# Will this change to a Trainium2 kernel pass its check?

The kernel runs 3 model parts in a row (internlm, longf, tinymoe) on the 8 cores of one Trainium2 chip. It is written with Tile and Bass and kept as a source tree under src/, which a build step joins into one file. The check builds it, runs it in the instruction-level simulator with the race detector on, and compares the outputs with a reference. The source before the change passes.

## The change

~~~diff
--- a/src/internlm/config.py
+++ b/src/internlm/config.py
@@ -13,12 +13,7 @@
 CHUNKS = 2
 ANGLE_PARTS = (range(1), range(1, TILES))
 READ = 768
-NEAR_COLUMNS = READ // 8
 FAR_COLUMNS = (WIDTH - READ) // 8
-BOTH = FAR_COLUMNS + NEAR_COLUMNS
-PACK = TILES * FAR_COLUMNS + NEAR_COLUMNS
 OWN = (TILES - 1) * ROWS
-BANK_OWNERS = 3
-def spot(i):
-    return slice(BOTH + (i - 1) * FAR_COLUMNS, BOTH + i * FAR_COLUMNS) if i else slice(0, BOTH)
+SPOT = 32
 
--- a/src/internlm/loads.py
+++ b/src/internlm/loads.py
@@ -1,7 +1,7 @@
 import concourse.bass as bass
 from src.common.stream import Load
 from src.common.types import P
-from src.internlm.config import ANGLE_PARTS, CHUNKS, READ, ROWS, STEPS, TILES, WEIGHTS
+from src.internlm.config import ANGLE_PARTS, CHUNKS, FAR_COLUMNS, QUERIES, READ, ROWS, STEPS, TILES, WEIGHTS
 def projection_loads(k, plan, c, weights):
     size = STEPS // CHUNKS
     for w in weights:
@@ -25,8 +25,13 @@
     yield from angle_loads(k, plan, 1)
     yield from x[3:]
 def output_loads(k, plan, core):
-    yield Load(plan.w_o, plan.w_o[:], k.ins["internlm_w_o"][:, :].rearrange("(g p) n -> p g n", p=P))
-    for i in range(1, TILES):
-        mine = plan.x_rows[(i - 1) * ROWS : i * ROWS, :]
+    w = k.ins["internlm_w_o"]
+    heads = w[bass.ds(core * (QUERIES * P), QUERIES * P), 0:READ].rearrange("(g p) n -> p g n", p=P)
+    yield Load(plan.w_near, plan.w_near[:], heads)
+    for i in range(TILES):
+        mine = plan.x_rows[i * ROWS : (i + 1) * ROWS, :]
         yield Load(plan.x_rows, mine, k.ins["internlm_x"][bass.ds(core * ROWS + i * P, ROWS), 0:READ])
+def far_loads(k, plan, core):
+    src = k.ins["internlm_w_o"][:, bass.ds(core * FAR_COLUMNS + READ, FAR_COLUMNS)].rearrange("(r g p) n -> p r g n", g=QUERIES, p=P)
+    yield Load(plan.w_far, plan.w_far[:], src, "gpsimd")
 
--- a/src/internlm/output.py
+++ b/src/internlm/output.py
@@ -1,64 +1,55 @@
 from src.common import rows
 from src.common.evac import copy
 from src.common.first import on_first
-from src.common.norms import add_parts
 from src.common.pe import chain
-from src.common.types import ALU, CORES, ENGINE, F32, P
-from src.internlm.config import BANK_OWNERS, BOTH, FAR_COLUMNS, NEAR_COLUMNS, OWN, QUERIES, READ, ROWS, TILES, spot
+from src.common.types import CORES, ENGINE, F32, P
+from src.internlm.config import FAR_COLUMNS, OWN, QUERIES, READ, ROWS, SPOT, TILES
 HALVES = rows.columns(0, READ, READ // 2)
-FAR, FIRST = slice(0, FAR_COLUMNS), slice(FAR_COLUMNS, BOTH)
-def share(k, banks, plan, i, columns):
-    bank = banks.take("share", [P, columns.stop - columns.start], F32)
-    chain(k.nc, bank[:], [(plan.mixed[i][:, g, :], plan.w_o[:, g, columns]) for g in range(QUERIES)])
-    return bank[:]
 def near_part(k, link, plan, i, engines=("act", "dve")):
     part = plan.near_part.take()
     for columns, engine in zip(HALVES, engines):
-        copy(k.nc, engine, part[:, columns], share(k, k.parts, plan, i, columns))
+        bank = k.parts.take("share", [P, READ // 2], F32)
+        chain(k.nc, bank[:], [(plan.mixed[i][:, g, :], plan.w_near[:, g, columns]) for g in range(QUERIES)])
+        copy(k.nc, engine, part[:, columns], bank[:])
     rows.scatter(link, plan.near_parts[i][:], part[:])
+def own_rows(plan, i):
+    return plan.y_rows[(i - 1) * SPOT : (i - 1) * SPOT + ROWS, :] if i else plan.y_first[:]
+def sum_rows(k, plan, i):
+    out, spot = own_rows(plan, i), slice((i - 1) * SPOT, (i - 1) * SPOT + ROWS) if i else slice(0, ROWS)
+    mine = k.consts.ident[: OWN + ROWS, i * ROWS : (i + 1) * ROWS]
+    for columns, engine in zip(HALVES, ("act", "dve")):
+        bank = k.flips.take("sums", [P, READ // 2], F32)[spot, :]
+        chain(k.nc, bank, [(mine, plan.x_rows[:, columns]), (k.consts.owners(), plan.near_parts[i][:, columns])])
+        copy(k.nc, engine, out[:, columns], bank)
 def near_sum(k, link, plan, i):
-    mine = k.consts.ident[:OWN, (i - 1) * ROWS : i * ROWS]
-    for columns, engine in zip(HALVES, ("act", "dve")):
-        bank = k.flips.take("sums", [ROWS, READ // 2], F32)
-        pairs = [(mine, plan.x_rows[:, columns]), (k.consts.owners(), plan.near_parts[i][:, columns])]
-        chain(k.nc, bank[:], pairs)
-        copy(k.nc, engine, plan.y_rows[i][:, columns], bank[:])
-    rows.gather(link, plan.y_near[i][:], plan.y_rows[i][:])
-def by_owners(columns, width, count):
-    for first in range(0, CORES, count):
-        owners = slice(first, min(first + count, CORES))
-        yield owners, slice(columns + owners.start * width, columns + owners.stop * width)
-def far_part(k, link, plan, i, engines=("act", "dve")):
-    part, n = plan.far_part.take(), 0
-    part = part[:] if i == 0 else part[:, :, FAR]
-    for width, first, count, mine in ((FAR_COLUMNS, READ, BANK_OWNERS, FAR), (NEAR_COLUMNS, 0, CORES // 2, FIRST))[: 2 if i == 0 else 1]:
-        for owners, columns in by_owners(first, width, count):
-            bank = share(k, k.parts if i == 1 else k.far, plan, i, columns)
-            copy(k.nc, engines[n % len(engines)], part[:, owners, mine], bank.rearrange("t (s c) -> t s c", c=width))
-            n += 1
-    link.scatter(plan.far_parts[i][:], part, "R t S c -> S t R c")
-def far_sum(k, plan, i):
-    out = plan.y_far[:, spot(i)]
-    add_parts(k.nc, out, plan.far_parts[i][:])
-    k.nc.vector.tensor_tensor(out, out, plan.x_far[:, spot(i)], ALU.add)
+    sum_rows(k, plan, i)
+    rows.gather(link, plan.y_near[i][:], own_rows(plan, i))
+def gather_heads(link, plan, i):
+    link.gather(plan.mix_all[i][:], plan.mixed[i][:], "R e g t -> S e R g t")
+def own_far(plan, i):
+    return plan.y_far[:, i * FAR_COLUMNS : (i + 1) * FAR_COLUMNS]
+def project_far(k, plan, i):
+    out = k.far.take("far", [P, FAR_COLUMNS], F32)
+    heads = [(plan.mix_all[i][:, r, g, :], plan.w_far[:, r, g, :]) for r in range(CORES) for g in range(QUERIES)]
+    chain(k.nc, out[:], [(k.consts.ident[:], own_far(plan, i)), *heads])
+    copy(k.nc, "act", own_far(plan, i), out[:])
 def send_far(link, plan):
-    plan.landed = link.to_first([plan.far[:, :, :]], [(lambda rank: plan.far[rank, :, :], plan.y_far[:])])
+    pairs = [(lambda rank: plan.far[rank, :, :], plan.y_far[:]), (lambda rank: plan.first[rank, :, :], plan.y_first[:])]
+    plan.landed = link.to_first([plan.far[:, :, :], plan.first[:, :, :]], pairs)
 def store_near(k, plan, tiles):
     def store():
         for i in tiles:
             k.nc.sync.dma_start(out=k.outs[0][i * P : (i + 1) * P, 0:READ], in_=plan.y_near[i][:])
     on_first(k.tc, store)
 def store_far(k, link, plan):
-    out, far = k.outs[0], plan.far[1:, :, :].rearrange("r p c -> p r c")
-    def others(rows, first, width):
-        return rows[:, first + width : first + CORES * width].rearrange("t (r c) -> t r c", c=width)
+    out, far, queue = k.outs[0], plan.far[1:, :, :].rearrange("r p c -> p r c"), k.nc.sync
     def store():
-        queue = k.nc.sync
+        own = plan.y_far[:].rearrange("p (i c) -> p i c", i=TILES)
+        queue.dma_start(out=out[:, READ : READ + FAR_COLUMNS].rearrange("(i p) c -> p i c", p=P), in_=own)
+        queue.dma_start(out=out[0:ROWS, 0:READ], in_=plan.y_first[:])
+        queue.dma_start(out=out[ROWS:P, 0:READ].rearrange("(r t) c -> r t c", t=ROWS), in_=plan.first[1:, :, :])
         for i in range(TILES):
-            tile = out[i * P : (i + 1) * P, :]
-            at = spot(i).start
-            for first, width, at in ((READ, FAR_COLUMNS, at), (0, NEAR_COLUMNS, at + FAR_COLUMNS))[: 1 if i else 2]:
-                queue.dma_start(out=tile[:, first : first + width], in_=plan.y_far[:, at : at + width])
-                queue.dma_start(out=others(tile, first, width), in_=far[:, :, at : at + width])
+            others = out[i * P : (i + 1) * P, READ + FAR_COLUMNS :].rearrange("t (r c) -> t r c", c=FAR_COLUMNS)
+            queue.dma_start(out=others, in_=far[:, :, i * FAR_COLUMNS : (i + 1) * FAR_COLUMNS])
     link.collect([plan.landed], store, ENGINE.SP)
 
--- a/src/internlm/plan.py
+++ b/src/internlm/plan.py
@@ -3,12 +3,10 @@
 from src.common.types import BF16, CORES, F32, P
 from src.internlm.config import (
     ANGLE_PARTS,
-    BOTH,
     CHUNKS,
     FAR_COLUMNS,
     HEAD,
     OWN,
-    PACK,
     QUERIES,
     READ,
     ROWS,
@@ -29,24 +27,26 @@
                 name, width = WEIGHTS[w]
                 self.w[c][w] = s.take(name, [P, STEPS // CHUNKS, width], BF16, "load-attn2")
         self.xT = Ring(a, "xT", [P, STEPS, P], BF16, A, 2, "attn1")
-        s = k.area(GATHERED, D + 36_864)
-        self.near_parts = {i: s.take("near_parts", [P, READ], BF16, "load-attn2") for i in tiles if i}
-        self.far_parts = [s.take("far_parts", [P, CORES, FAR_COLUMNS if i else BOTH], BF16, "load-crit2") for i in tiles]
-        self.w_o = s.take("w_o", [P, QUERIES, WIDTH], BF16, "load-crit2")
+        self.mix_all = [a.sbuf("mix_all", [P, CORES, QUERIES, P], BF16, GATHERED + 4096 * i, "load-crit2") for i in tiles]
+        s = k.area(D + 28_672, D + 36_864)
+        self.w_far = s.take("w_far", [P, CORES, QUERIES, FAR_COLUMNS], BF16, "load-crit2")
+        self.w_near = s.take("w_near", [P, QUERIES, READ], BF16, "load-crit2")
         s = k.area(Y_ALL, Y_ALL + 20_480)
         self.y_near = {i: s.take("y_near", [P, READ], BF16, "load-attn2") for i in tiles if i}
-        self.y_rows = {i: s.take("y_rows", [ROWS, READ], BF16, "attn1-ffn2") for i in tiles if i}
-        self.x_rows = s.take("x_rows", [OWN, READ], BF16, "load-attn2")
-        self.x_far = s.take("x_far", [P, PACK], BF16, "load-moe")
-        self.y_far = s.take("y_far", [P, PACK], BF16, "crit2-moe")
-        self.far = k.nc.dram_tensor("far", [CORES, P, PACK], BF16)
+        self.near_parts = {i: s.take("near_parts", [P, READ], BF16, "load-attn2") for i in tiles if i}
+        self.near_part = s.ring("near_part", [P, READ], BF16, 2, "attn1-attn2")
+        self.x_rows = s.take("x_rows", [OWN + ROWS, READ], BF16, "load-moe")
+        self.y_rows = s.take("y_rows", [P, READ], BF16, "attn1-ffn2")
+        self.y_far = s.take("y_far", [P, TILES * FAR_COLUMNS], BF16, "load-moe")
+        self.far = k.nc.dram_tensor("far", [CORES, P, TILES * FAR_COLUMNS], BF16)
+        self.first = k.nc.dram_tensor("first", [CORES, ROWS, READ], BF16)
+        self.near_parts[0] = a.sbuf("first_parts", [P, READ], BF16, GATHERED + 16_384, "moe")
+        self.y_first = a.sbuf("y_first", [ROWS, READ], BF16, GATHERED + 17_920, "moe")
         self.first_xT = a.sbuf("first_xT", [P, STEPS, P], BF16, A + 8192, "attn1-attn2")
-        self.near_part = s.ring("near_part", [P, READ], BF16, 2, "attn1-attn2")
         self.junk = Ring(a, "junk", [P, WIDTH], BF16, A + 24_576, 1, "load-attn1")
         self.xg = Ring(a, "xg", [P, WIDTH], BF16, A + 28_672, 2, "load-attn1")
         self.gain = a.sbuf("gain", [P, WIDTH], BF16, B + 25_600, "load-attn1")
         self.gain_row = a.sbuf("gain_row", [1, WIDTH], BF16, B + 29_696, "load")
-        self.far_part = Ring(a, "far_part", [P, CORES, BOTH], BF16, B + 25_600, 2, "proj1-attn2")
         s = k.area(WORK, WORK_END)
         self.angles = [
             [s.take(name, [P, len(part), HEAD // 2], BF16, "load-attn1") for name in ("cos", "sin")] for part in ANGLE_PARTS
--- a/src/internlm/tokens.py
+++ b/src/internlm/tokens.py
@@ -3,7 +3,7 @@
 from src.common.norms import inverse_root, mean_square
 from src.common.pe import flip
 from src.common.types import ALU, BF16, F32, P
-from src.internlm.config import EPS, FAR_COLUMNS, NEAR_COLUMNS, READ, STEPS, WIDTH, spot
+from src.internlm.config import EPS, FAR_COLUMNS, READ, STEPS, WIDTH
 HALF = STEPS // 2
 def spread_gain(k, plan):
     size = WIDTH // 4
@@ -25,10 +25,8 @@
     roots(k, plan, i, core)
 def roots(k, plan, i, core):
     inverse_root(k.nc, plan.root[:, i : i + 1], plan.mean_square[:, i : i + 1], EPS, k.consts.half[:])
-    mine = plan.x_far[:, spot(i)]
-    k.nc.gpsimd.tensor_copy(mine[:, :FAR_COLUMNS], plan.x[i][:, bass.ds(core * FAR_COLUMNS + READ, FAR_COLUMNS)])
-    if i == 0:
-        k.nc.gpsimd.tensor_copy(mine[:, FAR_COLUMNS:], plan.x[i][:, bass.ds(core * NEAR_COLUMNS, NEAR_COLUMNS)])
+    mine = plan.y_far[:, i * FAR_COLUMNS : (i + 1) * FAR_COLUMNS]
+    k.nc.gpsimd.tensor_copy(mine, plan.x[i][:, bass.ds(core * FAR_COLUMNS + READ, FAR_COLUMNS)])
 def flip_tokens(k, plan, i):
     xT = plan.flipped[i] = plan.xT.take() if i else plan.first_xT
     blocks = plan.scaled[i][:].rearrange("t (p s) -> t s p", s=STEPS)
--- a/src/longf/loads.py
+++ b/src/longf/loads.py
@@ -1,6 +1,7 @@
 import concourse.bass as bass
 from src.common.stream import Load
 from src.common.types import P
+from src.internlm.output import own_rows
 from src.longf.config import FIRST_TILE, HALF, HEAD, HEADS, NORMS, OWN, ROW_DOWN, ROW_NORMS, ROW_O, ROW_QKV, ROWS_A_TILE, TILES, WORKERS
 HEAD_COLUMNS = HEADS * HEAD
 def by_step(src):
@@ -27,6 +28,6 @@
     for j in range(TILES):
         for h in range(2):
             at = h * OWN + j * ROWS_A_TILE
-            rows = before.y_rows[FIRST_TILE + j][:, h * HALF : (h + 1) * HALF]
+            rows = own_rows(before, FIRST_TILE + j)[:, h * HALF : (h + 1) * HALF]
             k.nc.sync.dma_start(out=plan.x_own[at : at + ROWS_A_TILE, :], in_=rows)
 
--- a/src/longf/plan.py
+++ b/src/longf/plan.py
@@ -60,11 +60,10 @@
         self.y = s.take("y2", [P, HALF], BF16, "ffn2-out")
         s = k.area(WEIGHTS2 + 4608, WEIGHTS2 + 13_824)
         self.part = [s.take("part2", [P, CORES, STEPS // 2, OWN], BF16, "moe") for _ in range(2)]
-        s = k.area(GATHERED, GATHERED + 6144)
+        s = k.area(GATHERED + 4096, GATHERED + 16_384)
         self.midT_all = s.take("mid2T_all", [P, CORES, STEPS, OWN], BF16, "ffn2")
-        s = k.area(D + 34_816, D + 36_864)
+        self.parts = [s.take("parts2", [P, CORES, STEPS // 2 * OWN], BF16, "ffn2") for _ in range(2)]
+        s = k.area(GATHERED + 19_456, GATHERED + 20_480)
         self.x_own = s.take("x2_own", [P, HALF], BF16, "ffn2")
         self.eighth = s.take("b_down_eighth", [P, STEPS], F32, "ffn2")
-        s = k.area(D + 28_672, D + 36_864)
-        self.parts = [s.take("parts2", [P, CORES, STEPS // 2 * OWN], BF16, "ffn2") for _ in range(2)]
 
--- a/src/main.py
+++ b/src/main.py
@@ -5,7 +5,7 @@
     columns = ("internlm_w_q", "internlm_w_k", "internlm_w_v", "longf_w_up", "tinymoe_gates")
     experts = ("tinymoe_w_gate", "tinymoe_w_up", "tinymoe_w_down")
     spec = {name: (None, EIGHT) for name in columns} | {name: (EIGHT, None, None) for name in experts}
-    return spec | {"internlm_w_o": (EIGHT, None), "longf_b_up": (EIGHT,), "longf_w_down": (EIGHT, None)}
+    return spec | {"longf_b_up": (EIGHT,), "longf_w_down": (EIGHT, None)}
 def tile_stack_internlm_longf_tinymoe_kernel(tc, ins, outs):
     with ExitStack() as stack:
         run(tc, ins, outs, stack)
--- a/src/schedule.py
+++ b/src/schedule.py
@@ -9,6 +9,7 @@
 from src.internlm import output as output1
 from src.internlm import qkv as qkv1
 from src.internlm import tokens as tokens1
+from src.internlm.config import TILES as TILES1
 from src.internlm.plan import Plan as Plan1
 from src.longf import attention as attention2
 from src.longf import loads as loads2
@@ -23,7 +24,7 @@
 from src.tinymoe import tokens as tokens3
 from src.tinymoe.pipeline import Pipeline
 from src.tinymoe.plan import Plan as Plan3
-LATER_SENDS = 8
+LATER_SENDS = 9
 class Schedule:
     def __init__(self, k):
         self.k = k
@@ -44,7 +45,8 @@
         self.load(loads1.first_loads(self.k, self.one))
         self.core, self.pool_core = self.k.nc.sync.partition_id(), self.k.nc.gpsimd.partition_id()
         one, two = self.one, self.two
-        arrivals = (*one.near_parts.values(), *one.y_near.values(), *one.far_parts, two.near_mix_all, two.near_parts, two.near_out_rows)
+        near = [t for i in range(1, TILES1) for t in (one.near_parts[i], one.y_near[i])]
+        arrivals = (*near, *one.mix_all, two.near_mix_all, two.near_parts, two.near_out_rows)
         self.connect([t[:] for t in arrivals], len(arrivals), spare=LATER_SENDS)
     def internlm(self):
         k, p = self.k, self.one
@@ -58,6 +60,7 @@
             qkv1.project(k, p, i, c, (0,), (i, c) == (0, 0), c == 1)
         return {
             "load_w_o": lambda: self.load(loads1.output_loads(k, p, self.core)),
+            "load_far": lambda: self.load(loads1.far_loads(k, p, self.pool_core)),
             "stats": lambda i: tokens1.statistics(k, p, i, self.pool_core),
             "square": lambda i, half: tokens1.square_half(k, p, i, half),
             "add_squares": lambda i: tokens1.add_squares(k, p, i, self.pool_core),
@@ -83,8 +86,9 @@
             "mix": lambda i: attention1.mix_values(k, p, i),
             "near_part": lambda i, *engines: output1.near_part(k, self.link, p, i, engines or ("act", "dve")),
             "near_sum": lambda i: output1.near_sum(k, self.link, p, i),
-            "far_part": lambda i, *engines: output1.far_part(k, self.link, p, i, engines or ("act", "dve")),
-            "far_sum": lambda i: output1.far_sum(k, p, i),
+            "heads": lambda i: output1.gather_heads(self.link, p, i),
+            "far_out": lambda i: output1.project_far(k, p, i),
+            "first_sum": lambda: output1.sum_rows(k, p, 0),
             "send_far": lambda: output1.send_far(self.link, p),
             "store_near": lambda *tiles: output1.store_near(k, p, tiles),
             "store_far": lambda: output1.store_far(k, self.link, p),
@@ -92,9 +96,10 @@
     def longf(self):
         k, p = self.k, self.two
         def own_links():
-            self.connect([t[:] for t in (p.mix_all, p.midT_all, *p.parts)], 4, "own")
+            self.connect([t[:] for t in (p.mix_all, p.midT_all, *p.parts, self.one.near_parts[0])], 5, "own")
         def last_links():
-            self.connect([p.midT_all[:], self.three.parts[:], self.three.y_all[:], self.one.far[:, :, :]], 4, "last")
+            arrivals = (p.midT_all[:], self.three.parts[:], self.three.y_all[:], self.one.far[:, :, :], self.one.first[:, :, :])
+            self.connect(arrivals, 4, "last")
         group = attention2.near_group()
         tile = attention2.tile_group
         near_steps = (
--- a/src/score.py
+++ b/src/score.py
@@ -31,8 +31,10 @@
 mix = step("mix")
 near_part = step("near_part")
 near_sum = step("near_sum")
-far_part = step("far_part")
-far_sum = step("far_sum")
+heads = step("heads")
+far_out = step("far_out")
+first_sum = step("first_sum")
+load_far = step("load_far")
 send_far = step("send_far")
 store_near = step("store_near")
 store_far = step("store_far")
@@ -75,34 +77,36 @@
 load_lower = step("load_lower")
 INTERNLM = (
     spread_gain(), wake(20), scale(0), flip(0), stats(0), load_w_o(), load_biases(), load_rows(), load_lift(1, 0),
-    kv(0, 0), scale(1), flip(1), stats(1), kv(0, 1), raise_key(), turn_key(), scale(2), load_heads(),
+    kv(0, 0), scale(1), flip(1), stats(1), kv(0, 1), raise_key(), turn_key(), scale(2), load_heads(), load_far(),
     kv(1, 0), kv(1, 1), flip_key(), flip(2), stats(2), q(1, 0), q(1, 1), scale(3), raise_heads(1), turn(1), kv(2, 0),
     flip(3), stats(3), kv(2, 1), flip_heads(1), q(2, 0), score(1), begin_weights(1), q(2, 1), raise_heads(2), end_weights(1), turn(2),
     kv(3, 0), late_consts(), kv(3, 1), flip_weights(1), scale(4), q(3, 0), flip_heads(2), mix(1), q(3, 1), raise_heads(3),
-    score(2), begin_weights(2), turn(3), near_part(1, "act", "act"), square(4, 0), flip(4), flip_heads(3), end_weights(2), score(3), near_consts(),
-    flip_weights(2, "act", "act"), begin_weights(3), kv(4, 0), mix(2), kv(4, 1), end_weights(3), flip_weights(3), near_part(2), square(4, 1), add_squares(4), mix(3), q(4, 0),
-    near_part(3), q(4, 1), raise_heads(4), turn(4),
+    score(2), begin_weights(2), turn(3), near_part(1, "act", "act"), square(4, 0), flip(4), flip_heads(3), end_weights(2), score(3),
+    near_consts(), flip_weights(2, "act", "act"), begin_weights(3), kv(4, 0), mix(2), kv(4, 1), end_weights(3), flip_weights(3), near_part(2),
+    square(4, 1), add_squares(4), mix(3), q(4, 0), near_part(3), q(4, 1), raise_heads(4), turn(4),
 )
 CROSSING = (
-    near_sum(1), wake(8), near_sum(2), wake(8), near_sum(3), mark_sent(1), load_lift(1, 1, after=1), load_lift(0, 1),
+    near_sum(1), q(0, 0), near_sum(2), q(0, 1), raise_query(), near_sum(3), heads(1), heads(2), mark_sent(1), load_lift(1, 1, after=1),
+    load_lift(0, 1),
     flip_heads(4), score(4), flip2(0), begin_weights(4), project2(0), flip2(1), flip_heads2(0), project2(1), flip_heads2(1), flip2(2),
     project2(2), flip_heads2(2),
 )
 LONGF = (
-    near_attend(0), near_attend(1), end_weights(4), near(0), flip_weights(4), near_attend(2), mix(4), near_attend(3), mark_sent(2),
+    near_attend(0), near_attend(1), near(0), wake(10), near_attend(2), near_attend(3), heads(3), mark_sent(2),
     load_lift(0, 0, after=2), load_lower(0), load_small(),
-    near_part(4), q(0, 0), q(0, 1), flip_rows(), raise_query(), turn_query(), weigh2(0),
-    near(1), flip_query(), near(2), far_part(1, "act"), near(3), near(4), wake(4), near(5), near(6), near_sum(4),
-    weigh2(1), score(0), wake(8),
-    near(7), mark_sent(3), load_lift(2, 1, after=3), load_lift(2, 0), begin_weights(0), far_part(2), end_weights(0), flip2(3), project2(3),
-    flip_weights(0), flip_heads2(3), mix(0), far_part(3), widen_gain(),
+    end_weights(4), flip_weights(4), flip_rows(), mix(4), wake(8),
+    near(1), near_part(4, "act", "act"), far_out(1), near(2), near(3), near(4), wake(4), near(5), near(6), heads(4),
+    near_sum(4), turn_query(), flip_query(), weigh2(0), wake(8),
+    near(7), mark_sent(3), load_lift(2, 1, after=3), load_lift(2, 0), far_out(2), flip2(3), project2(3), weigh2(1), flip_heads2(3),
+    score(0), far_out(3), widen_gain(),
 )
 TINYMOE = (
-    flip3(), flip_weights2(0), mix2(0), weigh2(2), flip_weights2(1), lift(0, 0), mix2(1), lift(0, 1), far_part(4), far_part(0), load_own(), links(0),
-    flip_weights2(2), weigh2(3), mix2(2), lift(0, 2), lift(0, 3), flip_weights2(3), mix2(3), own(0), load_lower(1), load_lift(3),
-    load_lower(2), lift(1, 0), scales(), far_sum(1), lift(1, 1), lift(1, 2), factors(), gate(0), lift(1, 3), gate(1), far_sum(2),
-    spread_norm(0), spread_norm(1), lower(0), far_sum(3), lift(2, 0), lift(2, 1), own(1), lift(2, 2), lift(2, 3), own(2), mark_sent(6),
-    load_lift(4, after=6), load_lower(3), load_lower(4), far_sum(4), gate(2), lower(1), far_sum(0), expert(3), own_lift(0), own_lift(1), own_lift(2),
+    flip3(), flip_weights2(0), mix2(0), begin_weights(0), weigh2(2), flip_weights2(1), lift(0, 0), mix2(1), end_weights(0), lift(0, 1),
+    flip_weights2(2), weigh2(3), mix2(2), lift(0, 2), flip_weights(0), lift(0, 3), flip_weights2(3), mix(0), heads(0), mix2(3), far_out(4),
+    load_own(), links(0), own(0), load_lower(1), load_lift(3),
+    load_lower(2), lift(1, 0), scales(), near_part(0), lift(1, 1), far_out(0), lift(1, 2), factors(), gate(0), lift(1, 3), gate(1),
+    spread_norm(0), spread_norm(1), first_sum(), lower(0), lift(2, 0), lift(2, 1), own(1), lift(2, 2), lift(2, 3), own(2), mark_sent(6),
+    load_lift(4, after=6), load_lower(3), load_lower(4), gate(2), lower(1), expert(3), own_lift(0), own_lift(1), own_lift(2),
     own_lower(0), own_lower(1), own_lower(2), own(3), own_lower(3), own_lower(4), own_lower(5), own(4), links(1), send_far(),
     store_near(1, 2, 3, 4), expert(4), own(5), store_far(), lower(4), finish(0), own(6), own(7), finish(1), finish(2),
 )
--- a/src/tinymoe/plan.py
+++ b/src/tinymoe/plan.py
@@ -19,9 +19,9 @@
             self.up.append(a.sbuf("up", [P, STEPS, HIDDEN], BF16, lift + MATRIX, lift_life))
             self.down.append(a.sbuf("down", [P, HIDDEN_STEPS, WIDTH], BF16, lower, lower_life))
         s = k.area(WORK + 2048, WORK_END - 3296)
+        self.hT = s.take("hT", [P, STEPS, TOKENS], BF16, "moe-moe2")
         self.gated = s.ring("gated", [P, HIDDEN_STEPS, TOKENS], F32, 2, "moe-moe2")
         self.lifted = s.ring("lifted", [P, HIDDEN_STEPS, TOKENS], F32, 2, "moe-moe2")
-        self.hT = s.take("hT", [P, STEPS, TOKENS], BF16, "moe-moe2")
         self.root = s.take("root3", [P, TOKENS], F32, "moe-moe2")
         self.factor = s.take("factor", [P, EXPERTS, TOKENS], F32, "moe-moe2")
         source = SOURCE_WIDTH // P
@@ -37,7 +37,7 @@
         self.gain_raw = s.take("gain3", [P, STEPS // 2, 2], BF16, "attn2-moe2")
         self.gain = s.take("gain3_wide", [P, STEPS // 2, 2], F32, "attn2-moe2")
         self.gates = s.take("gates", [TOKENS, EXPERTS], BF16, "attn2-moe2")
-        s = k.area(GATHERED + 6144, GATHERED + 20_480)
+        s = k.area(D + 28_672, D + 36_864)
         self.parts = s.take("parts3", [TOKENS, CORES, COLUMNS], BF16, "ffn2-out")
         self.y_all = s.take("y3_all", [TOKENS, CORES, COLUMNS], BF16, "ffn2-out")
         self.total = s.take("total3", [TOKENS, COLUMNS], BF16, "ffn2-out")
~~~

## Review

The diff moves internlm tiles into GATHERED, Y_ALL and D areas and changes lifetimes. Which files make up the source tree, so that the memory, link and scheduling code can be located?

~~~text
$ wc -l src/*
    1 src/NAME
  206 src/build.py
   64 src/common/arena.py
   40 src/common/consts.py
   11 src/common/evac.py
   25 src/common/exchange.py
   30 src/common/first.py
   11 src/common/memory.py
   41 src/common/norms.py
   11 src/common/order.py
   15 src/common/pe.py
   29 src/common/program.py
    7 src/common/rows.py
   15 src/common/softmax.py
   23 src/common/stream.py
   11 src/common/types.py
   41 src/internlm/attention.py
   23 src/internlm/config.py
   31 src/internlm/loads.py
   63 src/internlm/output.py
   70 src/internlm/plan.py
   44 src/internlm/qkv.py
   38 src/internlm/tokens.py
   63 src/longf/attention.py
   23 src/longf/config.py
   31 src/longf/loads.py
   72 src/longf/near.py
   71 src/longf/own.py
   19 src/longf/params.py
   69 src/longf/plan.py
   14 src/longf/qkv.py
   11 src/longf/tokens.py
   11 src/main.py
  198 src/schedule.py
  108 src/score.py
   10 src/tinymoe/config.py
   41 src/tinymoe/experts.py
   18 src/tinymoe/loads.py
   16 src/tinymoe/output.py
   37 src/tinymoe/pipeline.py
   44 src/tinymoe/plan.py
   38 src/tinymoe/tokens.py
 1744 total
~~~

The listing shows 42 entries, with placement likely in src/common/arena.py and src/common/memory.py. How does the arena give addresses and lifetimes to tiles, and what does it check when two tiles share bytes?

~~~text
$ cat -n src/common/arena.py | sed -n '1,64p'
1	from math import prod
2	from src.common.types import BYTES
3	SLOT = 36_864
4	A, B, C, D = (n * SLOT for n in range(4))
5	SMALL = 4 * SLOT
6	END = 212_800
7	BANK = 2048
8	PHASES = ("load", "attn1", "proj1", "attn2", "crit2", "ffn2", "moe", "moe2", "out")
9	def size_of(shape, dtype):
10	    return -(-prod(shape[1:]) * BYTES[dtype] // 32) * 32
11	class Arena:
12	    def __init__(self, tc, stack):
13	        self.pool = stack.enter_context(tc.sbuf_pool(name="arena", bufs=1))
14	        self.banks = stack.enter_context(tc.psum_pool(name="banks", bufs=1))
15	        self.spots = []
16	        self.count = 0
17	    def fresh(self, name):
18	        self.count += 1
19	        return f"{name}_{self.count}"
20	    def claim(self, name, at, size, life):
21	        first, last = (PHASES.index(x) for x in (life.split("-") * 2)[:2])
22	        assert at % 32 == 0 and at + size <= END, (name, at, size)
23	        for other, lo, hi, since, until in self.spots:
24	            clash = at < hi and lo < at + size and first <= until and since <= last
25	            assert not clash, f"{name} and {other} share bytes"
26	        self.spots.append((name, at, at + size, first, last))
27	    def put(self, name, shape, dtype, at):
28	        label = self.fresh(name)
29	        return self.pool.tile(list(shape), dtype, name=label, tag=label, offset=at)
30	    def sbuf(self, name, shape, dtype, at, life):
31	        self.claim(name, at, size_of(shape, dtype), life)
32	        return self.put(name, shape, dtype, at)
33	    def psum(self, name, shape, dtype, bank):
34	        assert bank + -(-prod(shape[1:]) * BYTES[dtype] // BANK) <= 8, name
35	        label = self.fresh(name)
36	        return self.banks.tile(list(shape), dtype, name=label, tag=label, offset=bank * BANK)
37	class Area:
38	    def __init__(self, arena, start, end):
39	        self.arena, self.at, self.end = arena, start, end
40	    def _room(self, name, shape, dtype, count=1):
41	        at = self.at
42	        self.at += size_of(shape, dtype) * count
43	        assert self.at <= self.end, f"{name} ends at {self.at}, past {self.end}"
44	        return at
45	    def take(self, name, shape, dtype, life):
46	        return self.arena.sbuf(name, shape, dtype, self._room(name, shape, dtype), life)
47	    def ring(self, name, shape, dtype, count, life):
48	        return Ring(self.arena, name, shape, dtype, self._room(name, shape, dtype, count), count, life)
49	class Banks:
50	    def __init__(self, arena, banks, width=1):
51	        self.arena, self.places, self.turn = arena, banks[::width], 0
52	    def take(self, name, shape, dtype):
53	        bank = self.places[self.turn % len(self.places)]
54	        self.turn += 1
55	        return self.arena.psum(name, shape, dtype, bank)
56	class Ring:
57	    def __init__(self, arena, name, shape, dtype, at, count, life):
58	        self.arena, self.name, self.shape, self.dtype, self.at, self.count, self.turn = arena, name, list(shape), dtype, at, count, 0
59	        self.size = size_of(shape, dtype)
60	        arena.claim(name, at, self.size * count, life)
61	    def take(self):
62	        at = self.at + self.size * (self.turn % self.count)
63	        self.turn += 1
64	        return self.arena.put(self.name, self.shape, self.dtype, at)
~~~

The diff takes banks from k.parts, k.flips and k.far, and the listing shows src/common/program.py. Which banks do these rings share with others?

~~~text
$ cat -n src/common/program.py | sed -n '1,29p'
1	from src.common.arena import END, SMALL, Area, Arena, Banks
2	from src.common.consts import Consts
3	from src.common.order import Marks
4	from src.common.stream import Stream
5	CONSTANTS_END = SMALL + 1376
6	class Program:
7	    def __init__(self, tc, ins, outs, stack):
8	        self.tc, self.nc, self.ins, self.outs = tc, tc.nc, ins, outs
9	        self.arena = Arena(tc, stack)
10	        self.consts = Consts(self.nc, Area(self.arena, SMALL, CONSTANTS_END))
11	        self.marks = Marks(tc)
12	        self.stream = Stream(tc, self.marks)
13	        self.flips = Banks(self.arena, [0, 1])
14	        self.spread = Banks(self.arena, [2, 3, 4, 5])
15	        self.pairs = Banks(self.arena, [2, 3])
16	        self.wide = Banks(self.arena, [2, 3, 4, 5], width=2)
17	        self.turns = Banks(self.arena, [5, 4])
18	        self.mixes = Banks(self.arena, [5])
19	        self.heads = Banks(self.arena, [7, 6])
20	        self.parts = Banks(self.arena, [4, 5])
21	        self.far = Banks(self.arena, [6, 7])
22	        self.near = Banks(self.arena, [2, 3])
23	        self.scores = Banks(self.arena, [4, 5, 0, 1, 0, 1, 0, 1, 0, 1])
24	        self.sums = Banks(self.arena, [6, 7])
25	        self.lifts = Banks(self.arena, [2, 3, 4, 5])
26	        self.lone = Banks(self.arena, [0])
27	        self.own = Banks(self.arena, [0, 4, 5])
28	    def area(self, start=CONSTANTS_END, end=END):
29	        return Area(self.arena, start, end)
~~~

k.far, k.heads and k.sums share banks 6 and 7, while k.scores ends on banks 0 and 1 as do k.flips. Which bank and tile lives does internlm attention leave open between score(0), begin_weights(0), end_weights(0), flip_weights(0) and mix(0)?

~~~text
$ cat -n src/internlm/attention.py | sed -n '1,41p'
1	from src.common.evac import copy
2	from src.common.pe import chain, flip
3	from src.common.softmax import exponents, normalize
4	from src.common.types import BF16, F32, P
5	from src.internlm.config import HEAD, QUERIES, SCALE, TILES
6	BANK_TILES = 4
7	def score(k, plan, i, g):
8	    ring = (k.pairs if i else k.parts) if i < BANK_TILES else k.wide
9	    out = ring.take("score", [P, i + 1, P], F32)
10	    query, keys = plan.qkT[:, i, g, :], plan.qkT[:, :, QUERIES, :]
11	    for first in range(0, i + 1, BANK_TILES):
12	        last = min(first + BANK_TILES, i + 1)
13	        k.nc.tensor.matmul(out[:, first:last, :], lhsT=query, rhs=keys[:, first:last, :], start=True, stop=last <= i)
14	    chain(k.nc, out[:, i, :], [(k.consts.ident[:], k.consts.upto[:])], start=False)
15	    return out
16	def score_heads(k, plan, i):
17	    plan.scores[i] = [score(k, plan, i, g)[:].rearrange("t j r -> t (j r)") for g in range(QUERIES)]
18	def begin_weights(k, plan, i):
19	    tiles = plan.weighted[i] = [plan.weights.take() for _ in range(QUERIES)]
20	    flat = [t[:].rearrange("t j r -> t (j r)")[:, : (i + 1) * P] for t in tiles]
21	    plan.scored[i] = flat, plan.small.take()[:]
22	    exponents(k.nc, flat, plan.scores[i], SCALE, plan.scored[i][1])
23	def end_weights(k, plan, i):
24	    normalize(k.nc, *plan.scored[i])
25	def weigh(k, plan, i):
26	    score_heads(k, plan, i)
27	    begin_weights(k, plan, i)
28	    end_weights(k, plan, i)
29	def flip_weights(k, plan, i, engines=("dve", "act")):
30	    count = i + 1
31	    turned = plan.weightsT.take()
32	    for g, engine in enumerate(engines):
33	        bank = (k.flips if count == TILES else k.turns).take("turn", [P, count, P], BF16)
34	        flip(k.nc, bank, [plan.weighted[i][g][:, j, :] for j in range(count)], k.consts.ident)
35	        copy(k.nc, engine, turned[:, :count, g, :], bank[:])
36	    plan.weighted[i] = turned
37	def mix_values(k, plan, i):
38	    out = (k.sums if i == TILES - 1 else k.mixes).take("mix", [HEAD, QUERIES, P], F32)
39	    chain(k.nc, out[:], [(plan.v[:, j, :], plan.weighted[i][:, j]) for j in range(i + 1)])
40	    plan.mixed[i] = plan.mix.take()
41	    copy(k.nc, "act", plan.mixed[i][:], out[:])
~~~

score(0) takes k.parts, banks 4 and 5, and begin_weights(0) reads them, so they stay live across far_out(3), widen_gain, flip3, flip_weights2(0) and mix2(0). Which banks do flip_weights2, mix2 and weigh2 take in longf attention?

~~~text
$ cat -n src/longf/attention.py | sed -n '1,63p'
1	from dataclasses import dataclass
2	from src.common.evac import copy
3	from src.common.pe import chain, flip
4	from src.common.softmax import softmax
5	from src.common.types import BF16, CORES, F32, P
6	from src.longf.config import HEAD, HEADS, NEAR, NEAR_TILES, SCALE, TILES
7	@dataclass(frozen=True)
8	class Group:
9	    queries: slice
10	    count: int
11	    keys: range
12	def near_group():
13	    return Group(slice(1, 2 * NEAR, 2), NEAR, range(NEAR_TILES))
14	def tile_group(j):
15	    return Group(slice(j * P, (j + 1) * P), P, range(max(0, j - 1), min(TILES, j + 2)))
16	def masks(k, plan, group):
17	    if group.count == NEAR:
18	        return [(0, plan.near_mask)]
19	    own = group.queries.start // P
20	    return [(n * P, k.consts.since if key < own else k.consts.upto) for n, key in enumerate(group.keys) if key != own]
21	def score(k, plan, group, h):
22	    width = len(group.keys) * P
23	    out = k.scores.take("score2", [group.count, width], F32)
24	    mine = slice(h * HEAD, (h + 1) * HEAD)
25	    keys = plan.qkT[mine, 1, group.keys[0] * P : (group.keys[-1] + 1) * P]
26	    k.nc.tensor.matmul(out[:], lhsT=plan.qkT[mine, 0, group.queries], rhs=keys, start=True, stop=False)
27	    adds = masks(k, plan, group)
28	    for last, (at, mask) in enumerate(adds, 1):
29	        pair = (k.consts.ident[: group.count, : group.count], mask[:])
30	        chain(k.nc, out[:, at : at + mask.shape[-1]], [pair], start=False, stop=last == len(adds))
31	    return out
32	def score_heads(k, plan, group):
33	    plan.scored[group] = [score(k, plan, group, h)[:] for h in range(HEADS)]
34	def soften(k, plan, group):
35	    tiles = plan.weighted[group] = [plan.weights.take() for _ in range(HEADS)]
36	    flat = [t[: group.count].rearrange("t j r -> t (j r)")[:, : len(group.keys) * P] for t in tiles]
37	    softmax(k.nc, flat, plan.scored[group], SCALE, plan.small.take()[: group.count])
38	def weigh(k, plan, group):
39	    score_heads(k, plan, group)
40	    soften(k, plan, group)
41	def flip_weights(k, plan, group):
42	    turned = []
43	    for h, engine in enumerate(("dve", "act")):
44	        bank = k.flips.take("flip", [P, len(group.keys), group.count], BF16)
45	        weights = plan.weighted[group][h]
46	        flip(k.nc, bank, [weights[: group.count, n, :] for n in range(len(group.keys))], k.consts.ident)
47	        turned.append(plan.weightsT.take())
48	        copy(k.nc, engine, turned[h][:, : len(group.keys), : group.count], bank[:])
49	    plan.weighted[group] = turned
50	def mix_values(k, plan, group, out):
51	    sums = k.sums.take("mix2", [P, group.count], F32)
52	    for h in range(HEADS):
53	        at = 2 * HEADS * HEAD + h * HEAD
54	        turned = plan.weighted[group][h]
55	        pairs = [(plan.qkv[:, key, at : at + HEAD], turned[:, n, : group.count]) for n, key in enumerate(group.keys)]
56	        chain(k.nc, sums[h * HEAD : (h + 1) * HEAD, :], pairs)
57	    copy(k.nc, "act", out, sums[:] if group.count == NEAR else sums[:].rearrange("e (s t) -> e s t", s=CORES))
58	def owned(plan, j):
59	    return plan.mix[:].rearrange("e (s j t) -> e s j t", s=CORES, j=TILES)[:, :, j, :]
60	def gather_near(link, plan):
61	    link.gather(plan.near_mix_all[:], plan.near_mix[:], "R e t -> S e R t")
62	def scatter_own(link, plan):
63	    link.scatter(plan.mix_all[:], plan.mix[:], "R e (S t) -> S e R t")
~~~

flip_weights2 takes k.flips (0 and 1) and mix2 takes k.sums (6 and 7), so score(0) in 4 and 5 is untouched by them. Which k.lifts banks does src/tinymoe/experts.py keep live across flip_weights(0) and mix(0)?

~~~text
$ cat -n src/tinymoe/experts.py | sed -n '1,41p'
1	from src.common.pe import chain
2	from src.common.types import ALU, F32, FN, P
3	from src.tinymoe.config import BANK_COLUMNS, EXPERTS, HIDDEN_STEPS, SOURCE_WIDTH, STEPS, TOKENS, WIDTH
4	def lift_banks(k, count=2):
5	    return [k.lifts.take("lift", [P, HIDDEN_STEPS, TOKENS], F32) for _ in range(count)]
6	def lift_matrix(k, plan, w, bank, steps):
7	    for f in steps:
8	        last = chain(k.nc, bank[:, f, :], [(w[:, s, f * P : (f + 1) * P], plan.hT[:, s, :]) for s in range(STEPS)])
9	    return last
10	def lift(k, plan, x, quarter, sums):
11	    which, half = divmod(quarter, 2)
12	    if half == 0:
13	        sums += lift_banks(k, 1)
14	    lift_matrix(k, plan, (plan.gate, plan.up)[which][x], sums[which], (2 * half, 2 * half + 1))
15	def gate(k, plan, x, sums):
16	    nc = k.nc
17	    gated, lifted, hidden = plan.gated.take(), plan.lifted.take(), plan.hidden.take()
18	    wide = [P, HIDDEN_STEPS, TOKENS]
19	    nc.vector.tensor_tensor(gated[:], sums[0][:], plan.root[:].unsqueeze(1).to_broadcast(wide), ALU.mult)
20	    nc.scalar.activation(gated[:], gated[:], FN.Silu)
21	    nc.vector.tensor_tensor(lifted[:], sums[1][:], plan.factor[:, x, :].unsqueeze(1).to_broadcast(wide), ALU.mult)
22	    nc.vector.tensor_tensor(hidden[:], gated[:], lifted[:], ALU.mult)
23	    return hidden
24	def lower(k, plan, x, hidden, sums):
25	    if x == EXPERTS - 1:
26	        for c, bank in enumerate(sums):
27	            residual(k, plan, c, bank)
28	    for c, bank in enumerate(sums):
29	        for f in range(HIDDEN_STEPS):
30	            columns = plan.down[x][:, f, c * BANK_COLUMNS : (c + 1) * BANK_COLUMNS]
31	            first, last = (x, f) == (0, 0), (x, f) == (EXPERTS - 1, HIDDEN_STEPS - 1)
32	            end = k.nc.tensor.matmul(bank[:], lhsT=hidden[:, f, :], rhs=columns, start=first, stop=last, skip_group_check=True)
33	    return end
34	def residual(k, plan, c, bank):
35	    for at in range(0, BANK_COLUMNS, 2 * P):
36	        s = (c * BANK_COLUMNS + at) // (2 * P) % (SOURCE_WIDTH // (2 * P))
37	        for b in range(2):
38	            out = bank[:, at + b : at + 2 * P : 2]
39	            k.nc.tensor.matmul(out, lhsT=plan.yT[:, 2 * s + b, :], rhs=k.consts.eighth[:], start=False, stop=False, skip_group_check=True)
40	def output_banks(k):
41	    return [k.arena.psum("down3", [TOKENS, BANK_COLUMNS], F32, bank) for bank in (1, 6, 7)][: WIDTH // BANK_COLUMNS]
~~~

Expert 0 takes its lift banks one per two quarters from k.lifts (2, 3, 4, 5), and gate reads them later, so lift(1, 0) likely holds bank 4 when near_part(0) takes k.parts (4, 5). Which lines of src/ take from each bank ring, so that the turns can be counted?

~~~text
$ grep -rnE 'k\.(flips|spread|pairs|wide|turns|mixes|heads|parts|far|near|scores|sums|lifts|lone|own)\b|lift_banks|arena\.psum|\.psum\(' src
src/tinymoe/tokens.py:10:        bank, mine = k.flips.take("flip", [P, SOURCE_STEPS // 2, TOKENS], BF16), range(b, SOURCE_STEPS, 2)
src/tinymoe/tokens.py:21:    total = k.sums.take("squares", [TOKENS, 1], F32)
src/tinymoe/tokens.py:32:    root = k.sums.take("root", [P, TOKENS], F32)
src/tinymoe/tokens.py:35:    factor = k.sums.take("factor", [P, EXPERTS, TOKENS], F32)
src/tinymoe/experts.py:4:def lift_banks(k, count=2):
src/tinymoe/experts.py:5:    return [k.lifts.take("lift", [P, HIDDEN_STEPS, TOKENS], F32) for _ in range(count)]
src/tinymoe/experts.py:13:        sums += lift_banks(k, 1)
src/tinymoe/experts.py:41:    return [k.arena.psum("down3", [TOKENS, BANK_COLUMNS], F32, bank) for bank in (1, 6, 7)][: WIDTH // BANK_COLUMNS]
src/tinymoe/pipeline.py:3:from src.tinymoe.experts import lift_banks, lift_matrix, lower
src/tinymoe/pipeline.py:12:        banks, gated, lifted, hidden = lift_banks(k), plan.gated.take(), plan.lifted.take(), plan.hidden.take()
src/schedule.py:131:            "wake": lambda n: keep_warm(k.nc, k.flips.take("warm", [P, P], F32)[:], k.consts.ident[:], n),
src/schedule.py:132:            "warm": lambda n, bank=0: keep_warm(k.nc, k.arena.psum("warm", [P, 512], F32, bank)[:], p.w_o[:, 0, 0:512], 2 * n),
src/internlm/tokens.py:11:        columns, bank = slice(n * size, (n + 1) * size), k.spread.take("gain", [P, size], F32)
src/internlm/tokens.py:36:        bank = k.flips.take("flip", [P, HALF, P], BF16)
src/internlm/output.py:17:        copy(k.nc, engine, part[:, columns], share(k, k.parts, plan, i, columns))
src/internlm/output.py:22:        bank = k.flips.take("sums", [ROWS, READ // 2], F32)
src/internlm/output.py:36:            bank = share(k, k.parts if i == 1 else k.far, plan, i, columns)
src/internlm/attention.py:8:    ring = (k.pairs if i else k.parts) if i < BANK_TILES else k.wide
src/internlm/attention.py:33:        bank = (k.flips if count == TILES else k.turns).take("turn", [P, count, P], BF16)
src/internlm/attention.py:38:    out = (k.sums if i == TILES - 1 else k.mixes).take("mix", [HEAD, QUERIES, P], F32)
src/internlm/qkv.py:11:    plan.projected[i] = k.heads.take("qkv", [P, QKV], F32)
src/internlm/qkv.py:42:    bank = k.flips.take("flip", [P, len(heads), P], BF16)
src/common/arena.py:55:        return self.arena.psum(name, shape, dtype, bank)
src/longf/params.py:8:    bank = k.flips.take("flip", [P, BLOCKS, 8], BF16)
src/longf/tokens.py:9:    bank = k.flips.take("flip", [P, STEPS, P], BF16)
src/longf/near.py:21:    return [k.near.take(name, [count, HALF], F32) for _ in range(2)]
src/longf/near.py:41:        bank = k.flips.take("flip", [P, STEPS // 2, NEAR], BF16)
src/longf/near.py:48:    bank = k.sums.take("near_hidden", [P, HIDDEN_STEPS, NEAR], F32)
src/longf/own.py:10:    out = k.lone.take("out2", [P, HALF], F32)
src/longf/own.py:19:    bank = k.lone.take("flip", [P, BLOCKS, P], BF16)
src/longf/own.py:28:    out = k.sums.take("spread", [P, HALF], F32)
src/longf/own.py:34:    bank = k.own.take("hidden2", [P, TOKENS], F32)
src/longf/own.py:38:    bank = k.own.take("down2", [P, TOKENS], F32)
src/longf/own.py:53:    bank = k.lone.take("rows", [P, BLOCKS, P], F32)
src/longf/attention.py:23:    out = k.scores.take("score2", [group.count, width], F32)
src/longf/attention.py:44:        bank = k.flips.take("flip", [P, len(group.keys), group.count], BF16)
src/longf/attention.py:51:    sums = k.sums.take("mix2", [P, group.count], F32)
src/longf/qkv.py:7:    out = k.sums.take("qkv2", [P, QKV], F32)
src/longf/qkv.py:12:    bank = k.flips.take("flip", [P, 2, P], BF16)
~~~

k.lifts is taken through lift_banks alone, so lift(1, 0) takes its third bank, 4, and near_part(0) takes k.parts turns 10 and 11, banks 4 and 5, before lift(1, 1) and gate(1). Which page in docs/ describes tiles placed at an offset, and a later use of a tile whose bytes another tile took?

~~~text
$ grep -rnE 'offset=|same bytes|same slot|deadlock|share bytes|takes? over|last use|last access|placed' docs
(library or docs, not printed)
~~~

The grep pointed to docs/trainium-docs/programming-models/02-tile.md, lines 48 to 65, on tile offsets; line 62 names one case that stops the compile. What do those lines say when an older tile is used again after a newer tile took its bytes?

~~~text
$ cat -n docs/trainium-docs/programming-models/02-tile.md | sed -n '44,68p'
(library or docs, not printed)
~~~

Line 48, on tiles placed with offset=, says that the first write to a tile is held back until every earlier-written tile that shares bytes with it has been used for the last time, so near_part(0) on bank 4 would wait for gate(1) if program order is kept. How do lines 153 to 198 of src/schedule.py play the score, and do lift, gate, lower and expert hold the same bank lists that src/tinymoe/experts.py fills?

~~~text
$ cat -n src/schedule.py | sed -n '153,198p'
153	    def tinymoe(self):
154	        k, p = self.k, self.three
155	        sums, hidden = {}, {}
156	        def lift(x, *quarters):
157	            for quarter in quarters or range(4):
158	                experts3.lift(k, p, x, quarter, sums.setdefault(x, []))
159	        def gate(x):
160	            hidden[x] = experts3.gate(k, p, x, sums[x])
161	        pipeline = Pipeline(k.tc)
162	        def step(x):
163	            hidden[x] = pipeline.step(k, p, x, hidden[x - 1], self.sums)
164	        def lower(x):
165	            if x == 0:
166	                self.sums = experts3.output_banks(k)
167	            experts3.lower(k, p, x, hidden[x], self.sums)
168	        last_steps = (
169	            lambda: (output3.partial(k, p, self.sums), output3.scatter(self.link, p)),
170	            lambda: output3.finish(k, self.link, p),
171	            lambda: self.link.collect(
172	                [self.two.landed, p.landed],
173	                lambda: (own.store_output(k, self.two), output3.store(k, p)),
174	                ENGINE.SP,
175	                ENGINE.Activation,
176	            ),
177	        )
178	        return {
179	            "load_small": lambda: self.load(loads3.small_loads(k, p)),
180	            "load_lift": lambda x, *which: self.load(loads3.lift_loads(k, p, x, which or (0, 1))),
181	            "load_lower": lambda x: self.load(loads3.lower_loads(k, p, x)),
182	            "widen_gain": lambda: k.nc.scalar.copy(p.gain[:], p.gain_raw[:]),
183	            "flip3": lambda: tokens3.flip_tokens(k, p, self.two),
184	            "scales": lambda: tokens3.scales(k, p),
185	            "factors": lambda: tokens3.factors(k, p),
186	            "lift": lift,
187	            "gate": gate,
188	            "lower": lower,
189	            "expert": step,
190	            "finish": lambda n: last_steps[n](),
191	        }
192	def run(tc, ins, outs, stack):
193	    with tc.manual_schedule():
194	        s = Schedule(Program(tc, ins, outs, stack))
195	        s.begin()
196	        for steps in (score.INTERNLM, score.CROSSING, score.LONGF, score.TINYMOE):
197	            s.play(steps)
198	        s.links.close()
~~~

manual_schedule wraps the whole play, sums[x] is one list per expert, so lift(1, 0), lift(1, 1) and gate(1) share one bank 4 tile across near_part(0). The bank 4 hazard needs the engine of both sides: on which engine does chain in src/common/pe.py issue the products of lift(1, 1) and near_part(0)?

~~~text
$ cat -n src/common/pe.py | sed -n '1,15p'
1	from math import prod
2	from src.common.types import P
3	def chain(nc, out, pairs, start=True, stop=True):
4	    pairs = list(pairs)
5	    for n, (lhsT, rhs) in enumerate(pairs):
6	        last = nc.tensor.matmul(out, lhsT=lhsT, rhs=rhs, start=start and n == 0, stop=stop and n == len(pairs) - 1)
7	    return last
8	def flip(nc, out, blocks, ident):
9	    for n, block in enumerate(blocks):
10	        nc.tensor.transpose(out[: prod(block.shape[1:]), n, :], block, ident[: block.shape[0], : block.shape[0]])
11	def cut(ap, width=P):
12	    return [ap[:, at : at + width] for at in range(0, ap.shape[-1], width)]
13	def keep_warm(nc, out, rows, count):
14	    for _ in range(count):
15	        nc.tensor.matmul(out, lhsT=rows[:, 0:P], rhs=rows, start=True, stop=True)
~~~

chain issues nc.tensor.matmul, so lift(1, 0), near_part(0) and lift(1, 1) all stand in order on the tensor engine. near_part(0) needs bank 4 while the lift tile of expert 1 is half filled. Does the check report a cycle of waits?

## Verdict

1. The change adds the steps near_part(0), far_out(0) and first_sum between the expert steps of TINYMOE, and moves internlm, longf and tinymoe tiles.
2. score(0) keeps banks 4 and 5 until begin_weights(0); flip_weights2 takes 0 and 1, mix2 takes 6 and 7.
3. The heaviest risk is bank 4. k.lifts is [2, 3, 4, 5]; expert 0 takes 2 and 3, lift(1, 0) takes 4. near_part(0) then takes k.parts, [4, 5]. Previously far_part(0) ran before lift(1, 0), on k.far, 6 and 7.
4. lift(1, 1) and gate(1) use the lift tile afterwards. The first write to a tile placed by offset is held back until the last use of each earlier-written tile that shares bytes with it (02-tile.md line 48).
5. manual_schedule, here without engines=, keeps each engine's instructions in the order written, so near_part(0) waits for gate(1), which needs lift(1, 1) behind it on the tensor engine: a cycle.

Forecast: deadlock.

## The check

~~~text
tile_stack_internlm_longf_tinymoe.py: 40 modules, 1577 lines
E   concourse.bass_interp.DeadlockException: Deadlock detected!
E   Tile share_342_1931 (needed by I-1932, InstMatmult from src/common/pe.py:6) is waiting for a slot of tag 'share_342' (without tag= or offset=, a tile's tag is its name) of pool 'banks' (bufs=1); live tiles on the bytes of that tag's free slots: lift_339_1891.
E   Tile gate_99_209 (needed by I-3890, InstRemoteWaitInc from src/common/stream.py:19) is waiting for a slot of tag 'gate_99' (without tag= or offset=, a tile's tag is its name) of pool 'arena' (bufs=1); live tiles on the bytes of that tag's free slots: gate_90_200.
E   If tiles on the same bytes must be live at the same time, give one of them other bytes, for example with offset= or a larger ring window.
Core 0 deadlocked waiting for tile slot share_342_1931 (space=PSUM, bytes=262144, tag=Some("share_342_banks_100")) in I-1932
Core 0 deadlocked waiting for tile slot gate_99_209 (space=SB, bytes=1572864, tag=Some("gate_99_arena_97")) in I-3890
(cores stuck: [0]; every core's waits and its program are in check.log)
1 failed
~~~

## Finding the cause

The scheduler confirms the cycle: share_342 waits for lift_339, the half-filled tile in bank 4. Giving near_part(0) banks 6 and 7 through k.far needs those banks free there, and scales stands just ahead. Does src/tinymoe/tokens.py read its k.sums banks inside scales and factors alone?

~~~text
$ cat -n src/tinymoe/tokens.py | sed -n '1,38p'
1	from src.common.evac import scaled
2	from src.common.norms import scale_and_shift
3	from src.common.pe import chain, flip
4	from src.common.types import ALU, BF16, F32, FN, P
5	from src.longf.params import norm_of, pair_columns
6	from src.tinymoe.config import EPS, EXPERTS, SOURCE_WIDTH, STEPS, TOKENS
7	SOURCE_STEPS = SOURCE_WIDTH // P
8	def flip_tokens(k, plan, before):
9	    for b, engine in enumerate(("act", "dve")):
10	        bank, mine = k.flips.take("flip", [P, SOURCE_STEPS // 2, TOKENS], BF16), range(b, SOURCE_STEPS, 2)
11	        flip(k.nc, bank, [before.near_out_rows[:, pair_columns(n)] for n in mine], k.consts.ident)
12	        for n in mine:
13	            gain, bias = norm_of(before, "m", n, pairs=True)
14	            scale_and_shift(k.nc, engine, plan.yT[:, n, :], bank[:, n // 2, :], gain, bias)
15	    for n in range(STEPS):
16	        engine = "act" if n % 4 == 3 else "dve"
17	        scaled(k.nc, engine, plan.hT[:, n, :], plan.yT[:, n % SOURCE_STEPS, :], plan.gain[:, n // 2, n % 2 : n % 2 + 1])
18	def scales(k, plan):
19	    nc = k.nc
20	    nc.scalar.activation(plan.squares[:], plan.yT[:], FN.Square)
21	    total = k.sums.take("squares", [TOKENS, 1], F32)
22	    chain(nc, total[:], [(plan.squares[:, n, :], k.consts.one[:]) for n in range(SOURCE_STEPS)])
23	    nc.vector.tensor_scalar(plan.scale[:], total[:], scalar1=1.0 / SOURCE_WIDTH, scalar2=EPS, op0=ALU.mult, op1=ALU.add)
24	    nc.gpsimd.tensor_tensor(plan.scale[:], plan.scale[:], k.consts.half[:TOKENS, :], ALU.pow)
25	    nc.vector.tensor_copy(plan.high[:], plan.scale[:])
26	    nc.vector.tensor_tensor(plan.low[:], plan.scale[:], plan.high[:], ALU.subtract)
27	    for n, part in enumerate((plan.high, plan.low)):
28	        nc.vector.tensor_scalar_mul(plan.scales[:, n, :], k.consts.ident[:TOKENS, :TOKENS], part[:])
29	def factors(k, plan):
30	    nc = k.nc
31	    both = [plan.scales[:, n, :] for n in range(2)]
32	    root = k.sums.take("root", [P, TOKENS], F32)
33	    chain(nc, root[:], [(k.consts.one[:TOKENS, :].to_broadcast([TOKENS, P]), scale) for scale in both])
34	    nc.vector.tensor_copy(plan.root[:], root[:])
35	    factor = k.sums.take("factor", [P, EXPERTS, TOKENS], F32)
36	    for x in range(EXPERTS):
37	        chain(nc, factor[:, x, :], [(plan.gates[:, x : x + 1].to_broadcast([TOKENS, P]), scale) for scale in both])
38	    nc.vector.tensor_copy(plan.factor[:], factor[:])
~~~

The patch should go on the changed lines of src/internlm/output.py. How do the lines with near_part(0), lift(1, 0), links(0) and the bank take of near_part stand in the changed tree?

~~~text
$ grep -rnE 'near_part\(|lift\(1, 0\)|links\(0\)|k\.parts\.take|k\.far\.take' src
src/score.py:79:    spread_gain(), wake(20), scale(0), flip(0), stats(0), load_w_o(), load_biases(), load_rows(), load_lift(1, 0),
src/score.py:84:    score(2), begin_weights(2), turn(3), near_part(1, "act", "act"), square(4, 0), flip(4), flip_heads(3), end_weights(2), score(3),
src/score.py:85:    near_consts(), flip_weights(2, "act", "act"), begin_weights(3), kv(4, 0), mix(2), kv(4, 1), end_weights(3), flip_weights(3), near_part(2),
src/score.py:86:    square(4, 1), add_squares(4), mix(3), q(4, 0), near_part(3), q(4, 1), raise_heads(4), turn(4),
src/score.py:98:    near(1), near_part(4, "act", "act"), far_out(1), near(2), near(3), near(4), wake(4), near(5), near(6), heads(4),
src/score.py:106:    load_own(), links(0), own(0), load_lower(1), load_lift(3),
src/score.py:107:    load_lower(2), lift(1, 0), scales(), near_part(0), lift(1, 1), far_out(0), lift(1, 2), factors(), gate(0), lift(1, 3), gate(1),
src/schedule.py:87:            "near_part": lambda i, *engines: output1.near_part(k, self.link, p, i, engines or ("act", "dve")),
src/internlm/output.py:8:def near_part(k, link, plan, i, engines=("act", "dve")):
src/internlm/output.py:11:        bank = k.parts.take("share", [P, READ // 2], F32)
src/internlm/output.py:32:    out = k.far.take("far", [P, FAR_COLUMNS], F32)
~~~

scales reads total from k.sums once into plan.scale, and factors takes its own banks later, so banks 6 and 7 hold nothing kept at near_part(0), which src/score.py line 107 puts between lift(1, 0) and lift(1, 1). Does near_part(0) on k.far let the build schedule the kernel and the outputs match?

The message names share_342 from near_part, waiting for the bytes of lift_339. src/score.py line 107 now runs near_part(0) between lift(1, 0) and lift(1, 1). lift(1, 0) takes bank 4 as the third take of k.lifts and fills half of it; near_part(0) takes k.parts, banks 4 and 5, at line 11 of src/internlm/output.py. Its first matmul waits for the lift tile's last use, gate(1), which needs lift(1, 1), and that stands behind near_part(0) on the tensor engine under manual_schedule. The removed far_part(0) ran before lift(1, 0) and used k.far. The message's second line, gate_99 waiting for gate_90, is likely a consequence, since expert 4's matrices follow expert 1's in area B.

~~~diff
--- a/src/internlm/output.py
+++ b/src/internlm/output.py
@@ -8,7 +8,7 @@
 def near_part(k, link, plan, i, engines=("act", "dve")):
     part = plan.near_part.take()
     for columns, engine in zip(HALVES, engines):
-        bank = k.parts.take("share", [P, READ // 2], F32)
+        bank = (k.far if i == 0 else k.parts).take("share", [P, READ // 2], F32)
         chain(k.nc, bank[:], [(plan.mixed[i][:, g, :], plan.w_near[:, g, columns]) for g in range(QUERIES)])
         copy(k.nc, engine, part[:, columns], bank[:])
     rows.scatter(link, plan.near_parts[i][:], part[:])
~~~

The build likely no longer finds a cycle, since banks 6 and 7 are free of kept sums when near_part(0) runs, and the second stuck tile likely disappears with it. The 8 cores then run and the outputs likely match the reference.

~~~text
tile_stack_internlm_longf_tinymoe.py: 40 modules, 1577 lines
Relative error of output 0 in the simulator: 3.739e-03
Relative error of output 1 in the simulator: 7.063e-03
Relative error of output 2 in the simulator: 8.037e-03
1 passed
~~~

## Why

In the changed src/score.py, near_part(0) stands between lift(1, 0) and lift(1, 1). lift(1, 0) takes bank 4 from k.lifts, and gate(1) reads that tile after lift(1, 1) has filled its other half. near_part(0) took k.parts, banks 4 and 5, so its first product waited for gate(1), while lift(1, 1) stood behind it on the tensor engine. Tile's scheduler stopped the build: share_342 waited for the bytes of lift_339. Taking k.far, banks 6 and 7, for tile 0 was the single edit, and the kernel then passed; the message's second wait, gate_99, was gone too, though no run isolates it.

In these runs near_part(0), placed inside the life of expert 1's lift tile, failed on that tile's bank and held on banks 6 and 7, while the source before the change had no internlm projection between lift(1, 0) and gate(1).

Read before the verdict: src/common/arena.py:1-64, src/common/program.py:1-29, src/internlm/attention.py:1-41, src/longf/attention.py:1-63, src/tinymoe/experts.py:1-41, docs/trainium-docs/programming-models/02-tile.md:44-68, src/schedule.py:153-198, src/common/pe.py:1-15.
